# Will this change to a Trainium2 kernel pass its check?

The kernel runs 3 model parts in a row (falcon, hunyuan, whisper) on the 8 cores of one Trainium2 chip. It is written with Tile and Bass and kept as a source tree under src/, which a build step joins into one file. The check builds it, runs it in the instruction-level simulator with the race detector on, and compares the outputs with a reference. The source before the change passes.

## The change

~~~diff
--- a/src/common/order.py
+++ b/src/common/order.py
@@ -1,4 +1,5 @@
 from collections import deque
+from concourse import mybir
 def run(gen):
     for _ in gen:
         pass
@@ -26,6 +27,8 @@
     def finish(self, count=None):
         for _ in range(len(self.queue) if count is None else count):
             run(self.queue.popleft())
+def behind(env, inst, other):
+    env.tc.add_manual_dep(inst.ins, other.ins.name, mybir.DependencyInfo(mybir.DependencyClass.Sync, mybir.DependencyReason.DATA), reason="order")
 def pe_us(columns, matmuls=0):
     return columns / 1950.0 + 0.003 * matmuls
 
--- a/src/falcon/alibi.py
+++ b/src/falcon/alibi.py
@@ -1,3 +1,4 @@
+from src.common.order import behind
 from src.common.types import ACTF, BF, F32
 from src.falcon.config import E, HEADS, K_AUG, T, V_W
 ONES = 1.0019378662109375
@@ -8,7 +9,7 @@
     fill(env.nc.vector, plan.k[E:E + 2, :, :], 1)
     fill(env.nc.gpsimd, plan.q[E:K_AUG, :, :], 0)
     env.nc.gpsimd.memset(plan.v[:, :, :, E:V_W], 1.0)
-def position_rows(env, plan, temp):
+def position_rows(env, plan, temp, other):
     nc = env.nc
     slope = env.tile("f_slope", [1, HEADS], BF, temp)
     env.stream.small(slope[:], env.ins["falcon_slope"][:].unsqueeze(0))
@@ -16,8 +17,9 @@
     q_row = env.tile("f_slope_row", [1, HEADS, T], BF, temp)
     digits = env.tile("f_digits", [1, 2, T], BF, temp)
     for j, pattern in enumerate(([[4, T // 4], [0, 4]], [[0, T // 4], [1, 4]])):
-        nc.gpsimd.iota(digits[:, j, :].rearrange("p (a b) -> p a b", b=4), pattern=pattern, base=0, channel_multiplier=0,
-                       allow_small_or_imprecise_dtypes=True)
+        made = nc.gpsimd.iota(digits[:, j, :].rearrange("p (a b) -> p a b", b=4), pattern=pattern, base=0, channel_multiplier=0,
+                              allow_small_or_imprecise_dtypes=True)
+        behind(env, made, other)
     nc.scalar.copy(slope_f[:], slope[:])
     one = env.tile("f_one_row", [1, T], BF, temp)
     fill(nc.gpsimd, one[:], 1)
--- a/src/falcon/qkv.py
+++ b/src/falcon/qkv.py
@@ -24,5 +24,6 @@
         add_row(env, flat, fold.bv_row[:], 128)
         for k in range(KD):
             nc.tensor.matmul(flat, h[:, k, 128 * j:128 * j + 128], weight(env, "v", k), start=False, stop=k == KD - 1)
-        nc.scalar.copy(plan.v[:, t0 // 128 + j, :, 0:E], ps[:])
+        last = nc.scalar.copy(plan.v[:, t0 // 128 + j, :, 0:E], ps[:])
+    return last
 
--- a/src/falcon/stages.py
+++ b/src/falcon/stages.py
@@ -10,7 +10,7 @@
 from src.falcon.fold import Fold
 from src.falcon.norm1 import Norm1
 from src.falcon.norm2 import Norm2
-from src.falcon.plan import Plan
+from src.falcon.plan import Plan, ffn_loads as plan_loads
 from src.falcon.scores import RowMax
 from src.sbuf_map import ATT, SMALL
 GROUPS = ((0, 1), (1, 1), (2, 2), (4, 2), (6, 2))
@@ -55,9 +55,9 @@
         for g, (i0, n) in enumerate(GROUPS):
             if 0 < g < len(GROUPS) - 1:
                 turn(g + 1)
-            if g == 2:
-                position_rows(env, plan, span.sub(15 * 1024))
-            qkv.project(env, plan, fold, hs[g], 128 * i0, 128 * n, (2, 3, 4, 5, 6))
+            last = qkv.project(env, plan, fold, hs[g], 128 * i0, 128 * n, (2, 3, 4, 5, 6))
+            if g == 1:
+                position_rows(env, plan, span.sub(15 * 1024), last)
         env.stream.done(*[f"f_w{w}{part}" for part in range(2) for w in "qkv"])
     def attention(self, before_mix):
         env, plan, ins = self.env, self.plan, self.env.ins
@@ -91,6 +91,7 @@
     def output(self):
         env, plan = self.env, self.plan
         self.x1 = env.tile("f_x1", [128, D], F32, plan.att.end - D * 4)
+        self.last_down = plan_loads(env.ins)[-1]
         self.norm = Norm2(env, self.own, self.x1, self.gain, self.bias, plan.small, plan.rest.start + 4096)
         mix.project(env, self.all_mix, self.b_o, self.norm, (0, 1, 2, 3))
         self.norm.finish()
@@ -110,6 +111,7 @@
         for q in range(1, 4):
             self.norm.send(q, self.alls[q], mine, 4 + q % 2)
         env.stream.hold(self.alls[3][:])
+        env.stream.side(self.last_down, self.plan.rest.start + 62464)
         env.stream.pump()
         env.fill(8.0)
     def up(self, between):
@@ -129,11 +131,11 @@
         env.filler.add(self.later.products())
         run(first)
     def sum_columns(self):
+        self.env.stream.done(*[f"f_wdn{m}" for m in range(0, MH - 2, 2)])
         run(self.later.sums(slice(0, 2)))
     def close(self):
         env = self.env
-        run(self.later.sums(slice(2, 4)))
-        env.stream.done(*[f"f_wdn{m}" for m in range(0, MH, 2)])
+        yield from self.later.sums(slice(2, 4))
         self.every = env.nc.dram_tensor("falcon_every", [8, 128, D], BF, addr_space="Shared")
         env.exchange.gather(self.every[:, :, :], self.y[:], "R p f -> S R p f", "late")
     def store(self):
--- a/src/hunyuan/cross_kv.py
+++ b/src/hunyuan/cross_kv.py
@@ -13,21 +13,24 @@
     k_mine = env.tile("h_k_mine", [E, MINE, MEM], BF, temp)
     v_mine = env.tile("h_v_mine", [128, 2, MINE, V_W], BF, temp)
     nc.vector.memset(v_mine[:], 1.0)
-    w = env.stream.take("h_wckv")
+    w, norms = env.stream.take("h_wckv"), []
     for j in range(2):
-        part = temp.again_from()
-        turn_all(env, mem_t[:, j, :, :], mem[:, j, :], 128, 128, KM, banks[:1])
+        turn_all(env, mem_t[:, j, :, :], mem[:, j, :], 128, 128, KM, banks[j:j + 1])
         yield 0.6
-        ps = env.bank("h_ckv_ps", [128, 2 * MINE * E], F32, banks[1])
+    for j in range(2):
+        ps = env.bank("h_ckv_ps", [128, 2 * MINE * E], F32, banks[j])
         add_row(env, ps[:], bias[:], 128)
         for k in range(KM):
             nc.tensor.matmul(ps[:], mem_t[:, j, k, :], w[:, k, :], start=False, stop=k == KM - 1)
+        norms.append(env.tile("h_kn", [128, MINE, E], BF, temp))
+        head_norm(env, norms[j][:], [ps[:, 0:MINE * E]], MINE, E, EPS, temp, "h_ck")
+        env.evac.copy(v_mine[:, j, :, 0:E], ps[:, MINE * E:].rearrange("p (h e) -> p h e", h=MINE))
         yield 1.5
-        kn = env.tile("h_kn", [128, MINE, E], BF, part)
-        head_norm(env, kn[:], [ps[:, 0:MINE * E]], MINE, E, EPS, part, "h_ck")
-        env.evac.copy(v_mine[:, j, :, 0:E], ps[:, MINE * E:].rearrange("p (h e) -> p h e", h=MINE))
-        yield 0.0
-        turn_all(env, k_mine[:, :, 128 * j:128 * j + 128], kn[:].rearrange("p h e -> p (h e)"), 128, E, MINE, banks[:1], scale=gain)
-    env.exchange.gather(k_all[:].rearrange("p r h t -> p r (h t)"), k_mine[:].rearrange("p h t -> p (h t)"), stream="side")
-    env.exchange.gather(v_all[:].rearrange("p r j h e -> p r (j h e)"), v_mine[:].rearrange("p j h e -> p (j h e)"), stream="side")
+    def finish():
+        for j, kn in enumerate(norms):
+            turn_all(env, k_mine[:, :, 128 * j:128 * j + 128], kn[:].rearrange("p h e -> p (h e)"), 128, E, MINE, banks[j:j + 1], scale=gain)
+        both = (k_all[:].rearrange("p r h t -> p r (h t)"), v_all[:].rearrange("p r j h e -> p r (j h e)"))
+        mine = (k_mine[:].rearrange("p h t -> p (h t)"), v_mine[:].rearrange("p j h e -> p (j h e)"))
+        env.exchange.run([(out, in_, {"repeat": "R p f -> S p R f"}) for out, in_ in zip(both, mine)], "side")
+    return finish
 
--- a/src/hunyuan/modulate.py
+++ b/src/hunyuan/modulate.py
@@ -7,9 +7,9 @@
     cond = env.tile("h_cond", [KD, 128], BF, temp)
     env.stream.load(cond[:], env.ins["hunyuan_cond"][0, :].rearrange("(k p) -> k p", p=128))
     return cond, row(env, "h_bmod", env.ins["hunyuan_b_mod"], temp)
-def compute(env, cond, bias, temp, banks):
+def condition(env, cond, temp, bank):
     nc = env.nc
-    ps = env.bank("h_cond_ps", [128, KD], BF, banks[0])
+    ps = env.bank("h_cond_ps", [128, KD], BF, bank)
     nc.tensor.transpose(ps[:], cond[:], env.consts.ident[0:KD, 0:KD])
     c = env.tile("h_cond_col", [128, KD], F32, temp)
     th = env.tile("h_tanh", [128, KD], F32, temp)
@@ -18,6 +18,9 @@
     nc.scalar.activation(th[:], c[:], ACTF.Tanh, scale=0.5)
     nc.vector.scalar_tensor_tensor(th[:], th[:], 1.0, c[:], ALU.add, ALU.mult)
     nc.vector.tensor_scalar_mul(s[:], th[:], 0.5)
+    return s
+def compute(env, s, bias, temp, banks):
+    nc = env.nc
     out = env.tile("h_mod_row", [1, WIDTH], F32, temp)
     w = env.stream.take("h_wmod")
     for n in range(3):
--- a/src/hunyuan/stages.py
+++ b/src/hunyuan/stages.py
@@ -32,18 +32,20 @@
         env, keep = self.env, self.keep
         span = temp.sub(6 * 1024)
         temp = temp.sub(temp.left)
+        self.k_all = env.tile("h_k_all", [E, 8, MINE, MEM], BF, keep)
+        self.v_all = env.tile("h_v_all", [128, 8, 2, MINE, V_W], BF, keep)
         g = self.vec[0].turn(self.small, banks[0])
         for n in g:
             env.nc.vector.tensor_scalar_mul(g[n], g[n], ROOT * (SCALE if "q" in n else 1.0))
         self.gain = {n: v[0:E, :] for n, v in g.items()}
-        self.b_up = self.vec[1].turn(self.small, banks[0])["b"]
+        self.b_up = self.vec[1].turn(self.small, banks[1])["b"]
         yield 0.1
-        every = yield from modulate.compute(env, *self.cond, span, banks)
-        self.k_all = env.tile("h_k_all", [E, 8, MINE, MEM], BF, keep)
-        self.v_all = env.tile("h_v_all", [128, 8, 2, MINE, V_W], BF, keep)
+        silu = modulate.condition(env, self.cond[0], span, banks[0])
+        self.finish_kv = yield from cross_kv.run(env, *self.text, self.gain["ckn"], self.k_all, self.v_all, temp, banks)
+        every = yield from modulate.compute(env, silu, self.cond[1], span, banks)
         self.mod_at = every, keep.sub(keep.left), span
-        yield from cross_kv.run(env, *self.text, self.gain["ckn"], self.k_all, self.v_all, temp.again(), banks)
     def modulation(self, bank):
+        self.finish_kv()
         self.mod, self.gates = modulate.fetch(self.env, *self.mod_at, bank)
     def attention_input(self, x):
         env, ins, temp = self.env, self.env.ins, self.map.tail.again()
@@ -57,7 +59,7 @@
                 yield lambda: ex.gather(mine[:], "R p k t -> S p k R t")
         norm_turn(env, mine, x, EPS, self.mod[1], self.mod[0], temp, "h_n1", (0, 1), 6.0, opened)
         env.stream.hold(self.h[:])
-    def projections(self):
+    def projections(self, between):
         env, nc, span = self.env, self.env.nc, self.map.qkv.again()
         q, k = (env.tile(n, [128, MINE, T], BF, span) for n in ("h_q", "h_k"))
         v = env.tile("h_v", [128, TILES, MINE, V_W], BF, span)
@@ -70,15 +72,16 @@
         project = qkv.Project(env, self.h, self.rows[0], (self.gain["qn"], self.gain["kn"]), q, k, v, self.map.exps)
         ps = project.multiply(0, (0, 1, 2, 3), 4)
         for pair in range(qkv.PAIRS):
+            if pair == 0:
+                between()
             n = project.norm(pair, ps)
             if pair + 1 < qkv.PAIRS:
                 ps = project.multiply(pair + 1, (0, 1, 2, 3), 4)
             else:
                 env.stream.done("h_wqkv")
-                env.fill(3.0)
             project.turn(pair, n, (5, 6))
         self.att = SelfAttention(env, q, k, v, self.map.pads.again(), self.map.exps)
-    def attention(self):
+    def attention(self, whisper):
         env, att, mixes, all_mix, span = self.env, self.att, self.mixes, self.all_mix, self.map.late_x.again()
         self.x1, self.xb_at = env.tile("h_x1", [OWN, D], F32, span), span.take(D * 2)
         self.xb = env.tile("h_xb", [OWN, D], BF, self.xb_at)
@@ -90,14 +93,19 @@
                 att.turn(head, mixes[head][:], 6)
                 ex.all_to_all(mixes[head][:])
         run(att.row_max(0, (0, 2)))
-        env.fill(2.0)
+        env.fill(1.5)
         att.max_rows(0, 6)
+        env.fill(1.0)
         merge(att.head(0, (2,), (4, 5)), att.row_max(1, (0,)), 1)
-        att.max_rows(1, 7)
+        att.max_rows(1, 6)
         close(0)
         run(att.head(1, (0, 2), (4, 5)))
-        env.fill(1.0)
+        env.fill(0.5)
         close(1)
+        env.filler.finish()
+        whisper.make_room()
+        whisper.fetch()
+        env.filler.add(whisper.before((6, 7)))
         self.project_mix(all_mix)
     def project_mix(self, all_mix):
         env, nc, x, gate = self.env, self.env.nc, self.x, self.gates[0]
@@ -111,7 +119,6 @@
         for r in range(8):
             for n in range(3):
                 add(r, 0, n, False)
-        env.fill(2.0)
         for n, (at, width) in enumerate(BLOCKS3):
             for r in range(8):
                 add(r, 1, n, r == 7)
@@ -124,6 +131,7 @@
         env, nc = self.env, self.env.nc
         span = self.map.cross.again()
         env.stream.side(self.w_up0, self.map.qkv.start)
+        env.fill(2.0)
         b_cq, b_co, self.b_down = self.late_rows
         x_t, mix_t = (env.tile(n, [128, KD, OWN], BF, span) for n in ("h_xt", "h_mixt"))
         q_t = env.tile("h_cq", [128, HEADS, OWN], BF, span)
--- a/src/sbuf_map.py
+++ b/src/sbuf_map.py
@@ -31,7 +31,7 @@
         assert self.b_down.end <= self.tail.start
         self.audio = at(w, SMALL + HALL - 2560, "cross keys and values")
         self.audio_w = at(w + SMALL + HALL, 8192, "w_ck"), at(work.end - 8192, 8192, "w_cv")
-        self.frames_t = self.audio.end, self.mem.start + 5120
+        self.frames_t = self.audio.end, self.late_x.start + 11264
         self.next = at(p0, 10752, "rows for the next layer")
         self.more = at(p0 + 10752, HALL, "the other rows, gathered")
         self.more_hid = at(self.audio.end, 2560 + 8192, "hidden of the other rows")
--- a/src/schedule.py
+++ b/src/schedule.py
@@ -22,7 +22,7 @@
         env.consts = Consts(env, sbuf_map.const)
         env.exchange, env.evac, env.filler = Exchange(env), Evac(env), Fill()
         env.stream = Stream(env, sbuf_map.ring)
-        env.stream.plan(falcon_plan.qkv_loads(ins) + falcon_plan.out_loads(ins) + falcon_plan.ffn_loads(ins))
+        env.stream.plan(falcon_plan.qkv_loads(ins) + falcon_plan.out_loads(ins) + falcon_plan.ffn_loads(ins)[:-1])
         env.stream.plan(hunyuan_plan.loads(ins) + whisper_plan.loads(ins))
         layers(env, sbuf_map)
 def layers(env, sbuf_map):
@@ -40,13 +40,9 @@
     whisper.fetch_vectors()
     hunyuan.attention_input(falcon.y[0:OWN, 0:D])
     env.filler.finish()
-    falcon.sum_columns()
-    hunyuan.projections()
-    falcon.close()
-    whisper.make_room()
-    whisper.fetch()
-    env.filler.add(whisper.before((6, 7)))
-    hunyuan.attention()
+    hunyuan.projections(falcon.sum_columns)
+    env.filler.add(falcon.close())
+    hunyuan.attention(whisper)
     hunyuan.cross_attention()
     hunyuan.norm3()
     x_at = sbuf_map.hand.start + D * 2
--- a/src/whisper/cross.py
+++ b/src/whisper/cross.py
@@ -2,18 +2,21 @@
 from src.whisper.config import E, HALF, HEADS, K_AUG, MEM, R_TILES, T, V_W
 from src.whisper.self_attn import normalize
 QUARTER = MEM // 4
-def attend(env, q_t, k_t, v, mix, span, triple, turn_bank, pair, out_bank):
+def attend(env, q_t, k_t, v, mix, span, pairs, turn_bank, pair, out_bank):
     nc, c = env.nc, env.consts
-    low, inv = (env.tile(n, [T, HEADS], F32, span) for n in ("w_clow", "w_cinv"))
+    inv = env.tile("w_cinv", [T, HEADS], F32, span)
+    low, low2 = env.tile("w_clow", [T, HEADS], F32, span), env.tile("w_clow2", [T, HEADS, 2], F32, span)
     pad = env.tile("w_pad", [T, HEADS, K_AUG], BF, span)
     nc.gpsimd.memset(pad[:], 0.0)
     for i in range(HEADS):
-        ps = env.bank("w_cs_ps", [T, 4, 512], F32, triple)
-        for n in range(4):
-            part = slice(QUARTER * (n % 2), QUARTER * (n % 2) + QUARTER)
-            nc.tensor.matmul(ps[:, n, 0:QUARTER], q_t[0:E, i, :], k_t[0:E, n // 2, i, part], start=True, stop=True)
-        nc.vector.tensor_reduce(low[:, i:i + 1], ps[:, :, 0:QUARTER], AX.XY, ALU.max, negate=True)
-        env.fill(1.0)
+        for half in range(2):
+            ps = env.bank("w_cs_ps", [T, 2, 512], F32, pairs[half])
+            for n in range(2):
+                nc.tensor.matmul(ps[:, n, 0:QUARTER], q_t[0:E, i, :], k_t[0:E, half, i, QUARTER * n:QUARTER * n + QUARTER], start=True, stop=True)
+            nc.vector.reduce_max(low2[:, i, half:half + 1], ps[:, :, 0:QUARTER], axis=AX.XY)
+        if i:
+            env.fill(0.5)
+    nc.vector.tensor_reduce(low[:], low2[:], AX.X, ALU.max, negate=True)
     nc.vector.tensor_copy(pad[:, :, E], low[:])
     nc.vector.tensor_tensor(pad[:, :, E + 1], low[:], pad[:, :, E], ALU.subtract)
     ps = env.bank("w_m_ps", [128, HEADS, T], F32, turn_bank)
--- a/src/whisper/cross_kv.py
+++ b/src/whisper/cross_kv.py
@@ -10,28 +10,30 @@
     mems, turned = {}, {}
     def fetch(j):
         if j < tiles:
-            mems[j] = env.tile("w_mem", [128, D], BF, mem_at[j % 2])
+            mems[j] = env.tile("w_mem", [128, D], BF, mem_at[j % len(mem_at)])
             env.stream.load(mems[j][:], ins["whisper_mem"][128 * j:128 * j + 128, :])
-    def turn(j):
+    def turn(j, part):
         if j < tiles:
-            turned[j] = env.tile("w_mem_t", [128, KD, 128], BF, mem_t_at[j % 2])
-            turn_all(env, turned[j], mems[j], 128, 128, KD, banks[0:1])
-            fetch(j + 2)
-    fetch(0)
-    fetch(1)
-    yield 0.3
-    turn(0)
-    yield 0.7
+            if not part:
+                turned[j] = env.tile("w_mem_t", [128, KD, 128], BF, mem_t_at[j % 2])
+            k = slice(5 * part, 5 * part + 5)
+            turn_all(env, turned[j][:, k, :], mems[j][:, 640 * part:], 128, 128, 5, banks[0:1])
+            if part:
+                fetch(j + len(mem_at))
+    for j in range(len(mem_at)):
+        fetch(j)
+    turn(0, 0)
+    yield 0.4
+    turn(0, 1)
+    yield 0.4
     for j in range(tiles):
-        turn(j + 1)
-        yield 0.7
         mem_t, cols = turned[j], slice(128 * j, 128 * j + 128)
         ps = env.bank("w_cv_ps", [128, G], F32, banks[1])
         add_row(env, ps[:], b_cv[:], 128)
         for k in range(KD):
             nc.tensor.matmul(ps[:], mem_t[:, k, :], w_cv[:, k, :], start=False, stop=k == KD - 1)
         env.evac.copy(v[:, j, :, 0:E], ps[:].rearrange("p (h e) -> p h e", h=HEADS))
-        yield 1.7
+        yield 2.0
         for c, (at, width) in enumerate(CHUNKS):
             ps = env.bank("w_ck_ps", [128, 128], F32, banks[c % 2])
             for k in range(KD):
@@ -39,7 +41,12 @@
             for i in range(width // E):
                 p = slice(E * i, E * i + E)
                 env.evac.affine(k_t[0:E, 0, at // E + i, cols], ps[p, :], 1.0, b_ck[p, c:c + 1])
-            yield 0.7
+            yield 0.9
+            if c == 1:
+                turn(j + 1, 0)
+                yield 0.4
+        turn(j + 1, 1)
+        yield 0.4
 def swap(env, k_t, v):
     half = R_TILES // 2
     k, frames = k_t[0:E, :, :, :].rearrange("p s h r -> p s (h r)"), "p j h e -> p (j h e)"
--- a/src/whisper/stages.py
+++ b/src/whisper/stages.py
@@ -28,7 +28,7 @@
         b_ck = env.tile("w_bck", [128, 3], F32, self.keep)
         env.nc.vector.tensor_copy(b_ck[:, 0:2], two["b"])
         env.nc.vector.tensor_copy(b_ck[:, 2:3], one["b"])
-        yield from cross_kv.run(env, self.b_cv, b_ck[:], self.k_t, self.v, (mem, mem + 2560), self.map.frames_t, banks)
+        yield from cross_kv.run(env, self.b_cv, b_ck[:], self.k_t, self.v, (mem, mem + 2560, mem + 5120), self.map.frames_t, banks)
     def run(self, x, y_at, quiet):
         env, ins, nc, cols = self.env, self.env.ins, self.env.nc, self.cols
         keep, span, temp = self.map.small3.again(), self.map.rows3.again(), self.map.temp3
@@ -49,7 +49,7 @@
         self_attn.to_rows(env, q_t, ps[0], SCALE, t, 3)
         self_attn.to_rows(env, k_t, ps[1], 1.0, t, 4)
         env.evac.copy(v[:, :, 0:E], ps[2][:].rearrange("p (h e) -> p h e", h=HEADS))
-        env.fill(2.0)
+        env.fill(0.5)
         self_attn.attend(env, q_t, k_t, v, mix, t, (5, 3, 4))
         t = temp.again()
         every = wide.gather_mix(env, mix, t, 4)
@@ -64,7 +64,7 @@
         self_attn.to_rows(env, q_t, ps[0], SCALE, t, 4)
         env.fill(1.0)
         quiet()
-        cross.attend(env, q_t, self.k_t, self.v, mix, t, 0, 4, (0, 1), 5)
+        cross.attend(env, q_t, self.k_t, self.v, mix, t, (0, 2), 4, (0, 1), 5)
         t = temp.again()
         every = wide.gather_mix(env, mix, t, 4)
         env.fill(5.0)
~~~

## Review

No result has been printed yet. The change moves Whisper's audio frames, gathers, stream loads and filler work. Where does src/sbuf_map.py place the regions named late_x, mem, audio, frames_t, hand, cross and qkv, and what are their sizes?

~~~text
$ cat -n src/sbuf_map.py | sed -n '1,70p'
1	from src.common.arena import Span
2	from src.falcon.ffn import RECVS, SENDS, SLOT
3	TOTAL = 212736
4	CONST, RING, HAND, KEEP = 2560, 57 * 1024, 5632, 27 * 1024
5	SMALL, ATT = 10 * 1024, 25088
6	HALL = 16896
7	X1 = 8192
8	class SbufMap:
9	    def __init__(self):
10	        span = Span(0, TOTAL, "sbuf")
11	        self.const, self.ring = span.sub(CONST, "constants"), span.sub(RING, "ring")
12	        self.hand = span.sub(HAND, "hand-over")
13	        self.keep = span.sub(KEEP, "kept")
14	        self.work = work = span.sub(span.left, "work")
15	        w, rest = work.start, work.start + SMALL + ATT
16	        assert ATT == HALL + X1
17	        def at(start, size, name):
18	            assert start + size <= work.end, name
19	            return Span(start, size, name)
20	        self.hall = at(w + SMALL, HALL, "h of all tokens")
21	        self.late_x = at(rest, 16384, "x1, xb and rows")
22	        p0 = rest + 16384
23	        quarter = (SENDS + RECVS) * SLOT // 4
24	        self.exps = at(p0, quarter, "P of head 0"), at(p0 + 2 * quarter, quarter, "P of head 1")
25	        self.pads = at(p0 + quarter, quarter, "self attention")
26	        self.mem = at(p0 + 3 * quarter, quarter, "audio frames")
27	        self.qkv = at(p0 + 4 * quarter, 14592, "q, k, v and mix")
28	        self.b_down = at(self.qkv.end, 3072, "row of w_down")
29	        self.tail = at(work.end - 12288, 12288, "rows and first norm")
30	        self.cross = at(p0, 3 * quarter, "cross attention")
31	        assert self.b_down.end <= self.tail.start
32	        self.audio = at(w, SMALL + HALL - 2560, "cross keys and values")
33	        self.audio_w = at(w + SMALL + HALL, 8192, "w_ck"), at(work.end - 8192, 8192, "w_cv")
34	        self.frames_t = self.audio.end, self.mem.start + 5120
35	        self.next = at(p0, 10752, "rows for the next layer")
36	        self.more = at(p0 + 10752, HALL, "the other rows, gathered")
37	        self.more_hid = at(self.audio.end, 2560 + 8192, "hidden of the other rows")
38	        self.small3 = at(self.keep.start, 8192 + 5760, "third layer's small tiles")
39	        self.rows3 = at(self.mem.start, quarter, "third layer's rows")
40	        self.temp3 = self.tail
~~~

The map puts late_x at rest for 16384 bytes, mem at p0 plus three quarters, and audio from w; frames_t takes audio.end and an offset that the change moves into late_x. The constants of Hunyuan and Whisper are not yet shown. Which values do src/hunyuan/config.py and src/whisper/config.py set?

~~~text
$ grep -rnE '^[A-Z_0-9, ]+ = ' src
src/hunyuan/config.py:2:T, D, HID = 768, 1408, 6144
src/hunyuan/config.py:3:OWN, TILES = OWN2, 6
src/hunyuan/config.py:4:HEADS, E = 16, 88
src/hunyuan/config.py:5:MINE = 2
src/hunyuan/config.py:6:KD, MH = D // 128, HID // 8 // 128
src/hunyuan/config.py:7:MEM, MEM_D = 256, 1024
src/hunyuan/config.py:8:KM = MEM_D // 128
src/hunyuan/config.py:9:EPS = 1e-6
src/hunyuan/config.py:10:SCALE = 0.106600358
src/hunyuan/config.py:11:ROOT = float(E) ** 0.5
src/hunyuan/config.py:12:N4 = D // 4
src/hunyuan/config.py:13:BLOCKS3 = ((0, 512), (512, 512), (1024, 384))
src/hunyuan/config.py:14:CHUNKS = ((0, 3), (3, 3), (6, 3), (9, 2))
src/hunyuan/config.py:15:M_ROW = 96
src/hunyuan/config.py:16:V_W = E + 2
src/hunyuan/modulate.py:4:WIDTH = 6 * D // 8
src/hunyuan/modulate.py:5:PART = WIDTH // 3
src/hunyuan/plan.py:4:SPEC = {
src/hunyuan/self_attn.py:4:HALF = T // 2
src/hunyuan/ffn.py:43:ALL_CHUNKS = ((0, D // 128),)
src/hunyuan/qkv.py:6:QK = 2 * MINE * E
src/hunyuan/qkv.py:7:PAIRS = 3
src/sbuf_map.py:3:TOTAL = 212736
src/sbuf_map.py:4:CONST, RING, HAND, KEEP = 2560, 57 * 1024, 5632, 27 * 1024
src/sbuf_map.py:5:SMALL, ATT = 10 * 1024, 25088
src/sbuf_map.py:6:HALL = 16896
src/sbuf_map.py:7:X1 = 8192
src/whisper/cross.py:4:QUARTER = MEM // 4
src/whisper/config.py:1:T, D, HID = 96, 1280, 5120
src/whisper/config.py:2:HEADS, E = 5, 64
src/whisper/config.py:3:G = HEADS * E
src/whisper/config.py:4:KD, MH = D // 128, HID // 8 // 128
src/whisper/config.py:5:MEM = 1536
src/whisper/config.py:6:R_TILES = MEM // 128
src/whisper/config.py:7:HALF = MEM // 2
src/whisper/config.py:8:EPS = 1e-5
src/whisper/config.py:9:SCALE = 0.125
src/whisper/config.py:10:N4 = D // 4
src/whisper/config.py:11:CHUNKS = ((0, 128), (128, 128), (256, 64))
src/whisper/config.py:12:K_AUG = 66
(84 lines in all)
~~~

The map left the order of stages open. In which order does src/schedule.py call the stages of the three layers?

~~~text
$ cat -n src/schedule.py | sed -n '1,75p'
1	from src.common.arena import Arena
2	from src.common.consts import Consts
3	from src.common.env import Env
4	from src.common.evac import Evac
5	from src.common.exchange import Exchange
6	from src.common.order import Fill
7	from src.common.stream import Stream
8	from src.common.types import BF, ENG
9	from src.falcon import plan as falcon_plan
10	from src.falcon.stages import Falcon
11	from src.hunyuan import plan as hunyuan_plan
12	from src.hunyuan.config import D, OWN
13	from src.hunyuan.stages import Hunyuan
14	from src.sbuf_map import SbufMap
15	from src.whisper import plan as whisper_plan
16	from src.whisper.config import D as WD, T as WT
17	from src.whisper.stages import Whisper
18	def run(tc, ins, outs):
19	    pools = tc.sbuf_pool(name="sbuf", bufs=1), tc.psum_pool(name="psum", bufs=1)
20	    with pools[0] as sbuf, pools[1] as psum, tc.manual_schedule(engines={ENG.SP, ENG.PE, ENG.Pool}):
21	        env, sbuf_map = Env(tc, ins, outs, Arena(sbuf, psum)), SbufMap()
22	        env.consts = Consts(env, sbuf_map.const)
23	        env.exchange, env.evac, env.filler = Exchange(env), Evac(env), Fill()
24	        env.stream = Stream(env, sbuf_map.ring)
25	        env.stream.plan(falcon_plan.qkv_loads(ins) + falcon_plan.out_loads(ins) + falcon_plan.ffn_loads(ins))
26	        env.stream.plan(hunyuan_plan.loads(ins) + whisper_plan.loads(ins))
27	        layers(env, sbuf_map)
28	def layers(env, sbuf_map):
29	    falcon, hunyuan, whisper = Falcon(env, sbuf_map), Hunyuan(env, sbuf_map), Whisper(env, sbuf_map)
30	    falcon.projections()
31	    falcon.attention(hunyuan.fetch)
32	    env.filler.add(hunyuan.before(sbuf_map.hall.again(), (6, 7)))
33	    falcon.output()
34	    falcon.send()
35	    def between():
36	        env.filler.finish()
37	        hunyuan.modulation(6)
38	    falcon.up(between)
39	    falcon.down_first(sbuf_map.hand.again())
40	    whisper.fetch_vectors()
41	    hunyuan.attention_input(falcon.y[0:OWN, 0:D])
42	    env.filler.finish()
43	    falcon.sum_columns()
44	    hunyuan.projections()
45	    falcon.close()
46	    whisper.make_room()
47	    whisper.fetch()
48	    env.filler.add(whisper.before((6, 7)))
49	    hunyuan.attention()
50	    hunyuan.cross_attention()
51	    hunyuan.norm3()
52	    x_at = sbuf_map.hand.start + D * 2
53	    x = env.tile("w_x", [WT, WD], BF, x_at)
54	    hunyuan.feed_next(x[:])
55	    env.fill(4.0)
56	    whisper.run(x, x_at, falcon.store)
57	    env.filler.finish()
58	    hunyuan.store()
~~~

Which spans do Hunyuan's fetch and projections tiles take?

~~~text
$ cat -n src/hunyuan/stages.py | sed -n '1,80p'
1	from contextlib import contextmanager
2	from src.common.arena import Span
3	from src.common.ffn import until_sent
4	from src.common.norms import inv_sqrt, norm_turn, normalize
5	from src.common.order import merge, run
6	from src.common.owners import BLOCKS, MORE, NEXT, rows_in_order
7	from src.common.turn import turn_all
8	from src.common.types import ALU, BF, F32
9	from src.common.vectors import Columns, add_row, row, rows_of
10	from src.hunyuan import cross, cross_kv, modulate, plan, qkv
11	from src.hunyuan.config import (BLOCKS3, CHUNKS, D, E, EPS, HEADS, KD, M_ROW, MEM, MH, MINE, N4, OWN, ROOT, SCALE, T,
12	                                TILES, V_W)
13	from src.hunyuan.ffn import ALL_CHUNKS, Part
14	from src.hunyuan.self_attn import SelfAttention
15	class Hunyuan:
16	    def __init__(self, env, sbuf_map):
17	        self.env, self.map = env, sbuf_map
18	        keep = sbuf_map.keep.again()
19	        self.small = keep.sub(1024)
20	        self.keep = keep.sub(keep.left)
21	    def fetch(self, temp):
22	        env, ins = self.env, self.env.ins
23	        w_mod, w_ckv = plan.loads_before(ins)
24	        env.stream.side(w_ckv, temp)
25	        self.text = cross_kv.inputs(env, temp)
26	        self.cond = modulate.inputs(env, temp)
27	        self.w_up0 = plan.up_loads(ins)[0]
28	        self.vec = (Columns(env, "h_gain", [(n, ins[f"hunyuan_g_{n}"], E) for n in ("qn", "kn", "cqn", "ckn")], self.small),
29	                    Columns(env, "h_bup", [("b", ins["hunyuan_b_up"], 128)], self.small))
30	        env.stream.side(w_mod, self.keep.start)
31	    def before(self, temp, banks):
32	        env, keep = self.env, self.keep
33	        span = temp.sub(6 * 1024)
34	        temp = temp.sub(temp.left)
35	        g = self.vec[0].turn(self.small, banks[0])
36	        for n in g:
37	            env.nc.vector.tensor_scalar_mul(g[n], g[n], ROOT * (SCALE if "q" in n else 1.0))
38	        self.gain = {n: v[0:E, :] for n, v in g.items()}
39	        self.b_up = self.vec[1].turn(self.small, banks[0])["b"]
40	        yield 0.1
41	        every = yield from modulate.compute(env, *self.cond, span, banks)
42	        self.k_all = env.tile("h_k_all", [E, 8, MINE, MEM], BF, keep)
43	        self.v_all = env.tile("h_v_all", [128, 8, 2, MINE, V_W], BF, keep)
44	        self.mod_at = every, keep.sub(keep.left), span
45	        yield from cross_kv.run(env, *self.text, self.gain["ckn"], self.k_all, self.v_all, temp.again(), banks)
46	    def modulation(self, bank):
47	        self.mod, self.gates = modulate.fetch(self.env, *self.mod_at, bank)
48	    def attention_input(self, x):
49	        env, ins, temp = self.env, self.env.ins, self.map.tail.again()
50	        self.x = x
51	        self.rows = rows_of(env, "h_bqkv", [ins[f"hunyuan_b_{n}"] for n in "qkv"], temp), row(env, "h_bo", ins["hunyuan_b_o"], temp)
52	        mine = env.tile("h_ht", [128, KD, OWN], BF, temp)
53	        self.h = env.tile("h_hall", [128, KD, T], BF, self.map.hall.start)
54	        @contextmanager
55	        def opened():
56	            with env.exchange.open(self.h[:].rearrange("p k (r t) -> p k r t", t=OWN)) as ex:
57	                yield lambda: ex.gather(mine[:], "R p k t -> S p k R t")
58	        norm_turn(env, mine, x, EPS, self.mod[1], self.mod[0], temp, "h_n1", (0, 1), 6.0, opened)
59	        env.stream.hold(self.h[:])
60	    def projections(self):
61	        env, nc, span = self.env, self.env.nc, self.map.qkv.again()
62	        q, k = (env.tile(n, [128, MINE, T], BF, span) for n in ("h_q", "h_k"))
63	        v = env.tile("h_v", [128, TILES, MINE, V_W], BF, span)
64	        self.mixes = [env.tile("h_mix", [E, 8, OWN], BF, span) for _ in range(MINE)]
65	        self.all_mix = [env.tile("h_all_mix", [E, 8, OWN], BF, span) for _ in range(MINE)]
66	        nc.gpsimd.memset(q[64:128, :, :], 0.0)
67	        nc.gpsimd.memset(k[64:128, :, :], 0.0)
68	        nc.gpsimd.memset(k[M_ROW:M_ROW + 2, :, :], 1.0)
69	        nc.gpsimd.memset(v[:, :, :, E:V_W], 1.0)
70	        project = qkv.Project(env, self.h, self.rows[0], (self.gain["qn"], self.gain["kn"]), q, k, v, self.map.exps)
71	        ps = project.multiply(0, (0, 1, 2, 3), 4)
72	        for pair in range(qkv.PAIRS):
73	            n = project.norm(pair, ps)
74	            if pair + 1 < qkv.PAIRS:
75	                ps = project.multiply(pair + 1, (0, 1, 2, 3), 4)
76	            else:
77	                env.stream.done("h_wqkv")
78	                env.fill(3.0)
79	            project.turn(pair, n, (5, 6))
80	        self.att = SelfAttention(env, q, k, v, self.map.pads.again(), self.map.exps)
~~~

Hunyuan's later stages are still unread. What do attention, project_mix and cross_attention in src/hunyuan/stages.py place and load?

~~~text
$ cat -n src/hunyuan/stages.py | sed -n '80,159p'
80	        self.att = SelfAttention(env, q, k, v, self.map.pads.again(), self.map.exps)
81	    def attention(self):
82	        env, att, mixes, all_mix, span = self.env, self.att, self.mixes, self.all_mix, self.map.late_x.again()
83	        self.x1, self.xb_at = env.tile("h_x1", [OWN, D], F32, span), span.take(D * 2)
84	        self.xb = env.tile("h_xb", [OWN, D], BF, self.xb_at)
85	        b_cq, b_co = (row(env, f"h_b{n}", env.ins[f"hunyuan_b_{n}"], span) for n in ("cq", "co"))
86	        self.late_rows = b_cq, b_co, row(env, "h_bdown", env.ins["hunyuan_b_down"], self.map.b_down.again())
87	        def close(head):
88	            with env.exchange.open(all_mix[head][:]) as ex:
89	                run(att.pending)
90	                att.turn(head, mixes[head][:], 6)
91	                ex.all_to_all(mixes[head][:])
92	        run(att.row_max(0, (0, 2)))
93	        env.fill(2.0)
94	        att.max_rows(0, 6)
95	        merge(att.head(0, (2,), (4, 5)), att.row_max(1, (0,)), 1)
96	        att.max_rows(1, 7)
97	        close(0)
98	        run(att.head(1, (0, 2), (4, 5)))
99	        env.fill(1.0)
100	        close(1)
101	        self.project_mix(all_mix)
102	    def project_mix(self, all_mix):
103	        env, nc, x, gate = self.env, self.env.nc, self.x, self.gates[0]
104	        temp = env.tile("h_gated", [OWN, D], F32, self.map.qkv.start)
105	        ps = [env.bank("h_y_ps", [OWN, width], F32, b) for b, (_, width) in enumerate(BLOCKS3)]
106	        def add(r, i, n, stop):
107	            at, width = BLOCKS3[n]
108	            nc.tensor.matmul(ps[n][:], all_mix[i][:, r, :], env.stream.take(f"h_wo{r}")[:, i, at:at + width], start=False, stop=stop)
109	        for n, (at, width) in enumerate(BLOCKS3):
110	            add_row(env, ps[n][:], self.rows[1][:, at:at + width], OWN)
111	        for r in range(8):
112	            for n in range(3):
113	                add(r, 0, n, False)
114	        env.fill(2.0)
115	        for n, (at, width) in enumerate(BLOCKS3):
116	            for r in range(8):
117	                add(r, 1, n, r == 7)
118	            c = slice(at, at + width)
119	            nc.vector.tensor_tensor(temp[:, c], ps[n][:], gate[:, c], ALU.mult)
120	            nc.vector.tensor_tensor(self.xb[:, c], temp[:, c], x[:, c], ALU.add)
121	            nc.gpsimd.tensor_tensor(self.x1[:, c], temp[:, c], x[:, c], ALU.add)
122	        env.stream.done(*[f"h_wo{r}" for r in range(8)])
123	    def cross_attention(self):
124	        env, nc = self.env, self.env.nc
125	        span = self.map.cross.again()
126	        env.stream.side(self.w_up0, self.map.qkv.start)
127	        b_cq, b_co, self.b_down = self.late_rows
128	        x_t, mix_t = (env.tile(n, [128, KD, OWN], BF, span) for n in ("h_xt", "h_mixt"))
129	        q_t = env.tile("h_cq", [128, HEADS, OWN], BF, span)
130	        mix = env.tile("h_cmix", [OWN, HEADS, E], BF, span)
131	        self.stats = env.tile("h_n3_st", [OWN, 3, 6], F32, span)
132	        temp = span.sub(15 * 1024)
133	        for k0, count in ((0, 4), (4, 4), (8, 3)):
134	            turn_all(env, x_t[:, k0:k0 + count, :], self.xb[:, 128 * k0:], OWN, 128, count, (4, 5))
135	        cross.queries(env, x_t, b_cq, self.gain["cqn"], q_t, temp.again(), (0, 1, 2, 3), (4, 5))
136	        att = cross.Attend(env, q_t, self.k_all, self.v_all, mix, temp.again())
137	        flat, done = mix[:].rearrange("p h e -> p (h e)"), 0
138	        att.scores(0, 0)
139	        for g in range(HEADS // 4):
140	            if g + 1 < HEADS // 4:
141	                att.scores(g + 1, 2 * ((g + 1) % 2))
142	            env.fill(1.5)
143	            att.sums(g, 4, 5)
144	            upto = (g + 1) * N4 // 128
145	            turn_all(env, mix_t[:, done:upto, :], flat[:, 128 * done:], OWN, 128, upto - done, (4,))
146	            done = upto
147	        def take(n, ps):
148	            at, width = BLOCKS3[n]
149	            c = slice(at, at + width)
150	            nc.vector.tensor_tensor(self.x1[:, c], ps, self.x1[:, c], ALU.add)
151	            nc.vector.bn_stats(self.stats[:, n, :], self.x1[:, c])
152	        names = [f"h_wco{k}" for k in range(KD)]
153	        cross.output(env, mix_t, lambda k: env.stream.take(names[k])[:, 0, :], b_co, names, take, (0, 1, 2))
154	    def norm3(self):
155	        env, nc, span = self.env, self.env.nc, Span(self.map.qkv.start + 8448, 6144)
156	        temp = self.map.mem.again()
157	        self.next_t = env.tile("h_next_t", [128, KD, NEXT], BF, span)
158	        self.more_t = env.tile("h_more_t", [128, KD, MORE], BF, span)
159	        self.x_more = env.tile("h_x_more", [MORE, D], F32, self.map.late_x.start + D * 6)
~~~

Placement by address passes through the Arena, not yet read. How does src/common/arena.py place overlapping tiles?

~~~text
$ cat -n src/common/arena.py | sed -n '1,60p'
1	from math import prod
2	from src.common.types import size_of
3	ALIGN = 32
4	BANK = 2048
5	def bytes_of(shape, dtype):
6	    return prod(shape[1:]) * size_of(dtype)
7	class Span:
8	    def __init__(self, start, size, name="span"):
9	        self.start, self.end, self.at, self.name = start, start + size, start, name
10	    def take(self, size):
11	        at = self.at
12	        self.at += -(-size // ALIGN) * ALIGN
13	        assert self.at <= self.end, f"{self.name}: {self.at - self.end} bytes too many"
14	        return at
15	    def sub(self, size, name=None):
16	        return Span(self.take(size), size, name or self.name)
17	    def again(self):
18	        return Span(self.start, self.end - self.start, self.name)
19	    def again_from(self):
20	        return Span(self.at, self.end - self.at, self.name)
21	    @property
22	    def left(self):
23	        return self.end - self.at
24	class Arena:
25	    def __init__(self, sbuf, psum):
26	        self.sbuf, self.psum = sbuf, psum
27	    def tile(self, name, shape, dtype, at):
28	        if isinstance(at, Span):
29	            at = at.take(bytes_of(shape, dtype))
30	        return self.sbuf.tile(list(shape), dtype, name=name, offset=at)
31	    def bank(self, name, shape, dtype, bank):
32	        return self.psum.tile(list(shape), dtype, name=name, offset=bank * BANK)
~~~

The diff adds behind to src/common/order.py beside Fill. How do merge and Fill.finish consume generators?

~~~text
$ cat -n src/common/order.py | sed -n '1,50p'
1	from collections import deque
2	def run(gen):
3	    for _ in gen:
4	        pass
5	def merge(main, other, ahead=0):
6	    gens = [other] * ahead + [main]
7	    for g in gens:
8	        next(g, None)
9	    live = [main, other]
10	    while live:
11	        for g in list(live):
12	            if next(g, live) is live:
13	                live.remove(g)
14	class Fill:
15	    def __init__(self):
16	        self.queue = deque()
17	    def add(self, gen):
18	        self.queue.append(gen)
19	    def fill(self, us):
20	        while self.queue and us > 0:
21	            took = next(self.queue[0], None)
22	            if took is None:
23	                self.queue.popleft()
24	            else:
25	                us -= took
26	    def finish(self, count=None):
27	        for _ in range(len(self.queue) if count is None else count):
28	            run(self.queue.popleft())
29	def pe_us(columns, matmuls=0):
30	    return columns / 1950.0 + 0.003 * matmuls
~~~

The order lines show that filler.finish ends falcon.close before make_room. The hazards now are frames_t[1] at late_x plus 11264 against h_bco, and h_x_more there. Which shape and type do row tiles in src/common/vectors.py get?

~~~text
$ grep -rnE '.*' src/common/vectors.py
1:from src.common.types import BF, F32
2:class Columns:
3:    def __init__(self, env, name, entries, temp):
4:        self.env, self.name, self.entries = env, name, entries
5:        self.counts = [v.shape[0] // w for _, v, w in entries]
6:        self.total = sum(self.counts)
7:        assert self.total <= 128
8:        self.raw = env.tile(name + "_raw", [self.total, 128], BF, temp)
9:        if any(w < 128 for _, _, w in entries):
10:            env.nc.gpsimd.memset(self.raw[:], 0.0)
11:        at = 0
12:        for (_, v, w), n in zip(entries, self.counts):
13:            env.stream.small(self.raw[at:at + n, 0:w], v[:].rearrange("(k p) -> k p", p=w))
14:            at += n
15:    def turn(self, span, bank):
16:        env, nc = self.env, self.env.nc
17:        out = env.tile(self.name + "_col", [128, self.total], F32, span)
18:        ps = env.bank(self.name + "_ps", [128, self.total], BF, bank)
19:        nc.tensor.transpose(ps[:], self.raw[:], env.consts.ident[0:self.total, 0:self.total])
20:        nc.vector.tensor_copy(out[:], ps[:])
21:        at, views = 0, {}
22:        for (key, _, _), n in zip(self.entries, self.counts):
23:            views[key] = out[:, at:at + n]
24:            at += n
25:        return views
26:def row(env, name, v, span):
27:    n = v.shape[0]
28:    t = env.tile(name, [1, n], BF, span)
29:    env.stream.small(t[:], v[:].unsqueeze(0))
30:    return t
31:def rows_of(env, name, vs, span):
32:    t = env.tile(name, [1, sum(v.shape[0] for v in vs)], BF, span)
33:    at = 0
34:    for v in vs:
35:        env.stream.small(t[:, at:at + v.shape[0]], v[:].unsqueeze(0))
36:        at += v.shape[0]
37:    return t
38:def spread(env, name, v, p, span):
39:    n = v.shape[0]
40:    t = env.tile(name, [p, n], BF, span)
(44 lines in all)
~~~

In the printed tiles h_x1 takes 5632 bytes, h_xb 2816 and two rows of D follow. Where is b_co last read in src/hunyuan/cross.py, and is the filler stepped between?

~~~text
$ cat -n src/hunyuan/cross.py | sed -n '1,66p'
1	from src.common.norms import head_norm
2	from src.common.order import run
3	from src.common.softmax import weigh
4	from src.common.turn import turn_all
5	from src.common.types import ACTF, ALU, AX, BF, F32
6	from src.common.vectors import add_row
7	from src.hunyuan.config import BLOCKS3, D, E, EPS, HEADS, KD, MEM, N4, OWN, V_W
8	class Dense:
9	    def __init__(self, env, weight, bias, blocks, banks):
10	        self.env, self.weight, self.blocks = env, weight, blocks
11	        self.ps = [env.bank("h_y_ps", [OWN, width], F32, b) for b, (_, width) in zip(banks, blocks)]
12	        for ps, (at, width) in zip(self.ps, blocks):
13	            add_row(env, ps[:], bias[:, at:at + width], OWN)
14	    def add(self, n, k, lhs, stop):
15	        at, width = self.blocks[n]
16	        self.env.nc.tensor.matmul(self.ps[n][:], lhs, self.weight(k)[:, at:at + width], start=False, stop=stop)
17	def queries(env, x_t, bias, gain, q_t, span, banks, turn_banks):
18	    names = [f"h_wcq{k}" for k in range(KD)]
19	    dense = Dense(env, lambda k: env.stream.take(names[k])[:, 0, :], bias, [(N4 * n, N4) for n in range(4)], banks)
20	    qn = env.tile("h_cqn", [OWN, HEADS, E], BF, span)
21	    for half in range(2):
22	        for k in range(KD):
23	            for n in (2 * half, 2 * half + 1):
24	                dense.add(n, k, x_t[:, k, :], k == KD - 1)
25	            if half:
26	                env.stream.done(names[k])
27	        head_norm(env, qn[:, 8 * half:8 * half + 8, :], [dense.ps[n][:] for n in (2 * half, 2 * half + 1)], 4, E, EPS, span.sub(3328), "h_cq")
28	    for half in range(2):
29	        env.fill(2.5)
30	        h = slice(8 * half, 8 * half + 8)
31	        turn_all(env, q_t[:, h, :], qn[:, h, :].rearrange("p h e -> p (h e)"), OWN, E, 8, turn_banks[half:half + 1], scale=gain)
32	class Attend:
33	    def __init__(self, env, q_t, k_all, v_all, mix, span):
34	        self.env, self.q_t, self.k_all, self.v_all, self.mix = env, q_t, k_all, v_all, mix
35	        self.low, self.inv = (env.tile(n, [OWN, HEADS], F32, span) for n in ("h_clow", "h_cinv"))
36	        self.p = env.tile("h_cp", [OWN, HEADS, MEM], BF, span)
37	        self.p_t = env.tile("h_cpt", [128, HEADS, 2, OWN], BF, span)
38	    def scores(self, g, bank):
39	        env, nc = self.env, self.env.nc
40	        ps = env.bank("h_cs_ps", [OWN, 4, MEM], F32, bank)
41	        for i in range(4):
42	            h = 4 * g + i
43	            nc.tensor.matmul(ps[:, i, :], self.q_t[0:E, h, :], self.k_all[:, h // 2, h % 2, :], start=True, stop=True)
44	        nc.vector.tensor_reduce(self.low[:, 4 * g:4 * g + 4], ps[:], AX.X, ALU.max, negate=True)
45	        for i in range(4):
46	            h = 4 * g + i
47	            nc.scalar.activation(self.p[:, h, :], ps[:, i, :], ACTF.Exp, bias=self.low[:, h:h + 1])
48	    def sums(self, g, turn_bank, out_bank):
49	        env, h = self.env, slice(4 * g, 4 * g + 4)
50	        turn_all(env, self.p_t[:, h, :, :].rearrange("p h j t -> p (h j) t"), self.p[:, h, :].rearrange("p h r -> p (h r)"), OWN, 128, 8, [turn_bank])
51	        run(weigh(env, lambda h: [((j, h), self.p_t[:, h, j, :]) for j in range(2)],
52	                  lambda jh: self.v_all[:, jh[1] // 2, jh[0], jh[1] % 2, 0:E + 1], h, E, self.mix[:, h, :], self.inv[:, h], out_bank))
53	def output(env, mix_t, weight, bias, names, take, banks):
54	    dense = Dense(env, weight, bias, BLOCKS3, banks)
55	    early = KD - 3
56	    for k in range(early):
57	        for n in range(3):
58	            dense.add(n, k, mix_t[:, k, :], False)
59	        env.stream.done(names[k])
60	    for n in range(3):
61	        for k in range(early, KD):
62	            dense.add(n, k, mix_t[:, k, :], k == KD - 1)
63	        take(n, dense.ps[n][:])
64	    env.stream.done(*names[early:])
65	    assert HEADS * E == D
~~~

Lines show that rows are BF16 of n elements, so h_bco lies at late_x plus 11264 to 14080, under all of frames_t[1] (2560 bytes), and cross.output reads it at Dense. Whether the Tile library refuses, waits or blocks when a tile is placed over one that is read later is open. Which file and lines under docs/ describe offset tiles whose bytes meet?

~~~text
$ grep -rnE '(offset=N|offset=.*tile|share bytes|same bytes|meets? .*bytes|tile\(.*offset)' docs
(library or docs, not printed)
~~~

The grep pointed to docs/trainium-docs/programming-models/02-tile.md lines 48 to 64: placed tiles may overlap, and a first write waits for the earlier tiles' users. Do these lines say what happens when an old tile's read stands in the program after the new tile's write?

~~~text
$ cat -n docs/trainium-docs/programming-models/02-tile.md | sed -n '46,66p'
(library or docs, not printed)
~~~

Only in part: by line 48 the first write to a tile placed by offset waits for the last use of every tile that was written before it on those bytes, and line 62 names a deadlock stop for a single instruction whose input tile and output tile share bytes. The filler decides whether turned[1] is written before Dense reads h_bco. What does src/whisper/cross_kv.py yield before its second turn, and how many microseconds are due?

~~~text
$ cat -n src/whisper/cross_kv.py | sed -n '1,62p'
1	from src.common.turn import turn_all
2	from src.common.types import BF, F32
3	from src.common.vectors import add_row
4	from src.whisper.config import CHUNKS, D, E, G, HEADS, KD, R_TILES
5	def run(env, b_cv, b_ck, k_t, v, mem_at, mem_t_at, banks):
6	    nc, ins, tiles = env.nc, env.ins, R_TILES // 2
7	    nc.gpsimd.memset(k_t[E:E + 2, :, :, :], 1.0)
8	    nc.gpsimd.memset(v[:], 1.0)
9	    w_ck, w_cv = env.stream.take("w_wck"), env.stream.take("w_wcv")
10	    mems, turned = {}, {}
11	    def fetch(j):
12	        if j < tiles:
13	            mems[j] = env.tile("w_mem", [128, D], BF, mem_at[j % 2])
14	            env.stream.load(mems[j][:], ins["whisper_mem"][128 * j:128 * j + 128, :])
15	    def turn(j):
16	        if j < tiles:
17	            turned[j] = env.tile("w_mem_t", [128, KD, 128], BF, mem_t_at[j % 2])
18	            turn_all(env, turned[j], mems[j], 128, 128, KD, banks[0:1])
19	            fetch(j + 2)
20	    fetch(0)
21	    fetch(1)
22	    yield 0.3
23	    turn(0)
24	    yield 0.7
25	    for j in range(tiles):
26	        turn(j + 1)
27	        yield 0.7
28	        mem_t, cols = turned[j], slice(128 * j, 128 * j + 128)
29	        ps = env.bank("w_cv_ps", [128, G], F32, banks[1])
30	        add_row(env, ps[:], b_cv[:], 128)
31	        for k in range(KD):
32	            nc.tensor.matmul(ps[:], mem_t[:, k, :], w_cv[:, k, :], start=False, stop=k == KD - 1)
33	        env.evac.copy(v[:, j, :, 0:E], ps[:].rearrange("p (h e) -> p h e", h=HEADS))
34	        yield 1.7
35	        for c, (at, width) in enumerate(CHUNKS):
36	            ps = env.bank("w_ck_ps", [128, 128], F32, banks[c % 2])
37	            for k in range(KD):
38	                nc.tensor.matmul(ps[0:width, :], w_ck[:, k, at:at + width], mem_t[:, k, :], start=k == 0, stop=k == KD - 1)
39	            for i in range(width // E):
40	                p = slice(E * i, E * i + E)
41	                env.evac.affine(k_t[0:E, 0, at // E + i, cols], ps[p, :], 1.0, b_ck[p, c:c + 1])
42	            yield 0.7
43	def swap(env, k_t, v):
44	    half = R_TILES // 2
45	    k, frames = k_t[0:E, :, :, :].rearrange("p s h r -> p s (h r)"), "p j h e -> p (j h e)"
46	    env.exchange.swap_pair([(k[:, 1, :], k[:, 0, :]), (v[:, half:, :, :].rearrange(frames), v[:, 0:half, :, :].rearrange(frames))], "pair")
~~~

Lines 26 to 42 with the diff put turn(1) early in the filler. The x_more tile at late_x plus 8448 and Whisper's third frame at mem plus 5120 stay open. Which temporaries do norm3 and feed_next in src/hunyuan/stages.py put there, and do filler steps run between them?

~~~text
$ cat -n src/hunyuan/stages.py | sed -n '154,212p'
154	    def norm3(self):
155	        env, nc, span = self.env, self.env.nc, Span(self.map.qkv.start + 8448, 6144)
156	        temp = self.map.mem.again()
157	        self.next_t = env.tile("h_next_t", [128, KD, NEXT], BF, span)
158	        self.more_t = env.tile("h_more_t", [128, KD, MORE], BF, span)
159	        self.x_more = env.tile("h_x_more", [MORE, D], F32, self.map.late_x.start + D * 6)
160	        mv, inv = env.tile("h_n3_mv", [OWN, 2], F32, temp), env.tile("h_n3_inv", [OWN, 1], F32, temp)
161	        xn = env.tile("h_n3_xn", [OWN, D], BF, temp)
162	        nc.vector.bn_aggr(mv[:], self.stats[:])
163	        inv_sqrt(env, inv[:], mv[:, 1:2], EPS, temp, "h_n3")
164	        normalize(env, xn[:], self.x1[:], mv[:, 0:1], inv[:])
165	        env.fill(5.0)
166	        parts = [env.bank("h_n3_ps", [128, 6, OWN], BF, b) for b in (4, 5)]
167	        for k in range(KD):
168	            nc.tensor.transpose(parts[k // 6][:, k % 6, :], xn[:, 128 * k:128 * k + 128], env.consts.ident[0:OWN, 0:OWN])
169	        def modulate_part(dst, t0, n):
170	            for k in range(KD):
171	                c = slice(k, k + 1)
172	                env.evac.affine(dst[:, k, :], parts[k // 6][:, k % 6, t0:t0 + n], self.mod[4][:, c], self.mod[3][:, c])
173	        self.part = Part(env, "h_next", NEXT, self.x1, self.gates[1])
174	        with self.part.opened(self.map.next.again()) as send:
175	            modulate_part(self.next_t, 0, NEXT)
176	            send(self.next_t)
177	        modulate_part(self.more_t, NEXT, MORE)
178	        nc.gpsimd.dma_start(out=self.x_more[:], in_=self.x1[NEXT:OWN, :])
179	    def feed_next(self, x):
180	        env, part, span = self.env, self.part, self.map.next.again()
181	        span.take(part.bytes)
182	        part.y = self.y_next = env.tile("h_y_next", [NEXT, D], BF, self.map.hand.start)
183	        self.y_more = env.tile("h_y_more", [MORE, D], BF, self.xb_at)
184	        self.more = Part(env, "h_more", MORE, self.x_more, self.gates[1], self.y_more)
185	        with self.more.opened(self.map.more.again(), "late") as send:
186	            send(self.more_t)
187	        env.fill(4.0)
188	        run(part.up(self.b_up, 1, span, (0, 1, 2)))
189	        down = part.down(self.late_rows[2], ALL_CHUNKS, span.sub(MH * 4 * NEXT * 8), span, (0, 1, 2), (3, 4, 5), early=True)
190	        run(until_sent(down))
191	        env.filler.add(self.feed_more(self.map.more_hid.again()))
192	        env.fill(4.0)
193	        with env.exchange.open(x) as ex:
194	            run(down)
195	            ex.gather(self.y_next[:, 0:x.shape[1]], "R p f -> S (R p) f")
196	    def feed_more(self, span):
197	        env = self.env
198	        yield from self.more.up(self.b_up, 2, span, (6, 7), last=True)
199	        yield from self.more.down(self.late_rows[2], CHUNKS, self.map.next.again(), span, (6, 7), (6, 7), "late")
200	        env.stream.done(*[f"h_wdn{m}" for m in range(0, MH, 2)])
201	        self.every = env.nc.dram_tensor("hunyuan_every", [8, OWN, D], BF, addr_space="Shared")
202	        env.exchange.run([(self.every[:, 0:NEXT, :], self.y_next[:], {"repeat": "R p f -> S R p f"}),
203	                          (self.every[:, NEXT:OWN, :], self.y_more[:], {"repeat": "R p f -> S R p f"})], "late")
204	    def store(self):
205	        for block in BLOCKS[0:2]:
206	            dst, src = rows_in_order(self.every, *block, D)(self.env.outs[1])
207	            self.env.nc.sync.dma_start(out=dst, in_=src)
~~~

The new frames_t[1], late_x+11264 to +13824, lies under h_bco, late_x+11264 to +14080, which the PE reads after the filler's second turn. What does the check say?

## Verdict

1. The change moves frames_t[1] from mem+5120 to late_x+11264, moves the last down load to a side load, delays Falcon's sums, merges two gathers and reorders h_ckv.
2. Before, w_mem_t[1] lay in mem, apart from late_x. Now h_x1 (5632), h_xb (2816) and h_bcq (2816) end at 11264; h_bco fills 11264 to 14080. w_mem_t[1] fills 11264 to 13824.
3. h_bco is read by add_row in Dense in cross.output. Ahead of it stand fills of 2.0, 2.5 twice and 1.5 four times. turn(1,0) is reached after 0.4+0.4+2.0+0.9+0.9 = 4.6. The Tile page makes the first write wait for the old tile's last use. PE is manually scheduled, so its matmuls on w_mem_t[1] stand ahead of that add_row and wait for the copy: a cycle. This weighs most.
4. h_n3_xn starts at mem+64 and, at 2816 bytes, meets w_mem[4] at mem+2560; turn(4,1) likely comes after its transposes, a likely second cycle.
5. Open: arguments of add_manual_dep, semaphore counts of the merged gather, banks in h_ckv and whisper cross.

Forecast: deadlock.

## The check

~~~text
tile_stack_falcon_hunyuan_whisper.py: 46 modules, 1938 lines
E   concourse.bass_interp.DeadlockException: Deadlock detected!
E   Tile f_h2t_2174 (needed by I-2194, InstTensorCopy from src/common/evac.py:16) is waiting for a slot of tag 'offset=116736 bytes=1024 bufs=1 align_bytes=32' of pool 'sbuf' (bufs=1); live tiles on the bytes of that tag's free slots: h_kn_2094, h_kn_2128.
E   Tile turn_ps_2226 (needed by I-2227, InstMatmult from src/common/turn.py:6) is waiting for a slot of tag 'offset=8192 bytes=2048 bufs=1 align_bytes=32' of pool 'psum' (bufs=1); all of that tag's slots are held by turn_ps_2177.
E   Tile f_h2t_2200 (needed by I-2220, InstTensorCopy from src/common/evac.py:15) is waiting for a slot of tag 'offset=117760 bytes=1024 bufs=1 align_bytes=32' of pool 'sbuf' (bufs=1); live tiles on the bytes of that tag's free slots: h_kn_2128.
E   If the tiles on a line above must be live at the same time, raise bufs= for their tag or give some of them another tag.
E   If tiles on the same bytes must be live at the same time, give one of them other bytes, for example with offset= or a larger ring window.
Core 0 deadlocked waiting for tile slot f_h2t_2174 (space=SB, bytes=131072, tag=Some("offset=116736 bytes=1024 bufs=1 align_bytes=32_sbuf_95")) in I-2194
Core 0 deadlocked waiting for tile slot turn_ps_2226 (space=PSUM, bytes=262144, tag=Some("offset=8192 bytes=2048 bufs=1 align_bytes=32_psum_98")) in I-2227
Core 0 deadlocked waiting for tile slot f_h2t_2200 (space=SB, bytes=131072, tag=Some("offset=117760 bytes=1024 bufs=1 align_bytes=32_sbuf_95")) in I-2220
(cores stuck: [0]; every core's waits and its program are in check.log)
1 failed
~~~

## Finding the cause

The check stopped at the build: the first writes of f_h2t wait for h_kn's bytes. Span mine is att.start+12288 = 116736, and hall also starts at att.start. Where does src/hunyuan/cross_kv.py place its tiles from temp, in what order and size?

~~~text
$ cat -n src/hunyuan/cross_kv.py | sed -n '1,45p'
1	from src.common.norms import head_norm
2	from src.common.turn import turn_all
3	from src.common.types import BF, F32
4	from src.common.vectors import add_row, rows_of
5	from src.hunyuan.config import E, EPS, KM, MEM, MEM_D, MINE, V_W
6	def inputs(env, temp):
7	    mem = env.tile("h_mem", [128, 2, MEM_D], BF, temp)
8	    env.stream.load(mem[:], env.ins["hunyuan_mem"][:, :].rearrange("(j p) c -> p j c", p=128))
9	    return mem, rows_of(env, "h_bckv", [env.ins["hunyuan_b_ck"], env.ins["hunyuan_b_cv"]], temp)
10	def run(env, mem, bias, gain, k_all, v_all, temp, banks):
11	    nc = env.nc
12	    mem_t = env.tile("h_mem_t", [128, 2, KM, 128], BF, temp)
13	    k_mine = env.tile("h_k_mine", [E, MINE, MEM], BF, temp)
14	    v_mine = env.tile("h_v_mine", [128, 2, MINE, V_W], BF, temp)
15	    nc.vector.memset(v_mine[:], 1.0)
16	    w, norms = env.stream.take("h_wckv"), []
17	    for j in range(2):
18	        turn_all(env, mem_t[:, j, :, :], mem[:, j, :], 128, 128, KM, banks[j:j + 1])
19	        yield 0.6
20	    for j in range(2):
21	        ps = env.bank("h_ckv_ps", [128, 2 * MINE * E], F32, banks[j])
22	        add_row(env, ps[:], bias[:], 128)
23	        for k in range(KM):
24	            nc.tensor.matmul(ps[:], mem_t[:, j, k, :], w[:, k, :], start=False, stop=k == KM - 1)
25	        norms.append(env.tile("h_kn", [128, MINE, E], BF, temp))
26	        head_norm(env, norms[j][:], [ps[:, 0:MINE * E]], MINE, E, EPS, temp, "h_ck")
27	        env.evac.copy(v_mine[:, j, :, 0:E], ps[:, MINE * E:].rearrange("p (h e) -> p h e", h=MINE))
28	        yield 1.5
29	    def finish():
30	        for j, kn in enumerate(norms):
31	            turn_all(env, k_mine[:, :, 128 * j:128 * j + 128], kn[:].rearrange("p h e -> p (h e)"), 128, E, MINE, banks[j:j + 1], scale=gain)
32	        both = (k_all[:].rearrange("p r h t -> p r (h t)"), v_all[:].rearrange("p r j h e -> p r (j h e)"))
33	        mine = (k_mine[:].rearrange("p h t -> p (h t)"), v_mine[:].rearrange("p j h e -> p (j h e)"))
34	        env.exchange.run([(out, in_, {"repeat": "R p f -> S p R f"}) for out, in_ in zip(both, mine)], "side")
35	    return finish
~~~

head_norm takes temporaries from the same span. Which shapes and how many bytes does head_norm in src/common/norms.py take?

~~~text
$ grep -rnE '.*' src/common/norms.py
1:from contextlib import nullcontext
2:from concourse import mybir
3:from src.common.types import ALU, AX, BF, F32
4:def inv_sqrt(env, out, in_, eps, span, name):
5:    nc, shape = env.nc, list(in_.shape)
6:    v, half, a = (env.tile(name + n, shape, F32, span) for n in ("_v", "_h", "_a"))
7:    nc.vector.tensor_scalar_add(v[:], in_, eps)
8:    bits = a[:].bitcast(mybir.dt.int32)
9:    nc.vector.tensor_scalar(bits, v[:].bitcast(mybir.dt.int32), 1, None, ALU.logical_shift_right)
10:    nc.vector.tensor_scalar(half[:], in_, eps, -0.5, ALU.add, ALU.mult)
11:    nc.vector.tensor_scalar(out.bitcast(mybir.dt.int32), bits, -1.0, float(0x5F3759DF), ALU.mult, ALU.add)
12:    for _ in range(3):
13:        if shape[1] == 1:
14:            nc.vector.scalar_tensor_tensor(a[:], out, half[:], out, ALU.mult, ALU.mult)
15:        else:
16:            nc.vector.tensor_tensor(a[:], out, out, ALU.mult)
17:            nc.vector.tensor_tensor(a[:], a[:], half[:], ALU.mult)
18:        nc.vector.scalar_tensor_tensor(out, a[:], 1.5, out, ALU.add, ALU.mult)
19:def row_stats(env, x, eps, span, name):
20:    nc, (p, width) = env.nc, x.shape
21:    parts = next(n for n in range(-(-width // 512), 9) if width % n == 0)
22:    step = width // parts
23:    stats = env.tile(name + "_st", [p, parts, 6], F32, span)
24:    mv = env.tile(name + "_mv", [p, 2], F32, span)
25:    for c in range(parts):
26:        nc.vector.bn_stats(stats[:, c, :], x[:, c * step:(c + 1) * step])
27:    nc.vector.bn_aggr(mv[:], stats[:])
28:    inv = env.tile(name + "_inv", [p, 1], F32, span)
29:    inv_sqrt(env, inv[:], mv[:, 1:2], eps, span, name)
30:    return mv[:, 0:1], inv[:]
31:def normalize(env, out, x, mean, inv):
32:    env.nc.vector.tensor_scalar(out, x, mean, inv, ALU.subtract, ALU.mult)
33:def head_norm(env, out, xs, heads, width, eps, span, name):
34:    nc, p, every = env.nc, xs[0].shape[0], heads * len(xs)
35:    sq = env.tile(name + "_sq", [p, every, width], F32, span)
36:    total, inv = (env.tile(name + n, [p, every], F32, span) for n in ("_sum", "_inv"))
37:    views = [x.rearrange("p (h e) -> p h e", h=heads) for x in xs]
38:    for j, x in enumerate(views):
39:        nc.scalar.square(sq[:, heads * j:heads * j + heads, :], x)
40:    nc.vector.reduce_sum(total[:], sq[:], axis=AX.X)
(62 lines in all)
~~~

Both halves of h_kn now stay live until modulation calls finish_kv. Which tiles does src/hunyuan/modulate.py leave in the 6144-byte span, and which bytes of it does fetch use later?

~~~text
$ cat -n src/hunyuan/modulate.py | sed -n '1,60p'
1	from src.common.types import ACTF, ALU, BF, F32
2	from src.common.vectors import add_row, row
3	from src.hunyuan.config import D, KD, OWN
4	WIDTH = 6 * D // 8
5	PART = WIDTH // 3
6	def inputs(env, temp):
7	    cond = env.tile("h_cond", [KD, 128], BF, temp)
8	    env.stream.load(cond[:], env.ins["hunyuan_cond"][0, :].rearrange("(k p) -> k p", p=128))
9	    return cond, row(env, "h_bmod", env.ins["hunyuan_b_mod"], temp)
10	def condition(env, cond, temp, bank):
11	    nc = env.nc
12	    ps = env.bank("h_cond_ps", [128, KD], BF, bank)
13	    nc.tensor.transpose(ps[:], cond[:], env.consts.ident[0:KD, 0:KD])
14	    c = env.tile("h_cond_col", [128, KD], F32, temp)
15	    th = env.tile("h_tanh", [128, KD], F32, temp)
16	    s = env.tile("h_silu", [128, KD], BF, temp)
17	    nc.vector.tensor_copy(c[:], ps[:])
18	    nc.scalar.activation(th[:], c[:], ACTF.Tanh, scale=0.5)
19	    nc.vector.scalar_tensor_tensor(th[:], th[:], 1.0, c[:], ALU.add, ALU.mult)
20	    nc.vector.tensor_scalar_mul(s[:], th[:], 0.5)
21	    return s
22	def compute(env, s, bias, temp, banks):
23	    nc = env.nc
24	    out = env.tile("h_mod_row", [1, WIDTH], F32, temp)
25	    w = env.stream.take("h_wmod")
26	    for n in range(3):
27	        c = slice(PART * n, PART * n + PART)
28	        ps = env.bank("h_mod_ps", [1, PART], F32, banks[n % len(banks)])
29	        add_row(env, ps[:], bias[:, c], 1)
30	        for k in range(KD):
31	            nc.tensor.matmul(ps[:], s[:, k:k + 1], w[:, k, c], start=False, stop=k == KD - 1)
32	        env.evac.copy(out[:, c], ps[:])
33	        yield 2.2
34	    mine = nc.dram_tensor("h_mod_mine", [WIDTH], F32)
35	    every = nc.dram_tensor("h_mod_all", [6 * D], F32)
36	    nc.gpsimd.dma_start(out=mine[:].unsqueeze(0), in_=out[:])
37	    env.exchange.gather(every[:], mine[:], "R e -> S (R e)", "side")
38	    return every
39	def fetch(env, every, span, temp, bank):
40	    nc = env.nc
41	    raw = env.tile("h_mod_raw", [6 * KD, 128], F32, temp)
42	    nc.gpsimd.dma_start(out=raw[:], in_=every[:].rearrange("(k p) -> k p", p=128))
43	    cols = env.tile("h_mod_col", [128, 6 * KD], F32, span)
44	    ps = env.bank("h_mod_turn", [128, 6 * KD], F32, bank)
45	    nc.tensor.transpose(ps[:], raw[:], env.consts.ident32[0:6 * KD, 0:6 * KD])
46	    nc.vector.tensor_copy(cols[:], ps[:])
47	    for j in (1, 4):
48	        nc.vector.tensor_scalar_add(cols[:, KD * j:KD * j + KD], cols[:, KD * j:KD * j + KD], 1.0)
49	    gates = []
50	    for j in (2, 5):
51	        g = env.tile(f"h_gate{j}", [OWN, D], F32, span)
52	        nc.gpsimd.dma_start(out=g[:], in_=every[D * j:D * j + D].unsqueeze(0).broadcast_to([OWN, D]))
53	        gates.append(g)
54	    part = {j: cols[:, KD * j:KD * j + KD] for j in range(6)}
55	    return part, gates
~~~

Lines 12 to 25 and head_norm place h_kn in temp, which starts at 104448+6144 = 110592. The 6144-byte span holds h_cond_col to h_mod_raw: 64+64+32+4224+512 = 4896 bytes by modulate.py. Which other callers of cross_kv.run, modulate.compute and f_h2t does src/ have?

~~~text
$ grep -rnE 'cross_kv\.run|modulate\.(condition|compute|fetch)|f_h2t|mod_at|finish_kv' src
src/hunyuan/stages.py:43:        silu = modulate.condition(env, self.cond[0], span, banks[0])
src/hunyuan/stages.py:44:        self.finish_kv = yield from cross_kv.run(env, *self.text, self.gain["ckn"], self.k_all, self.v_all, temp, banks)
src/hunyuan/stages.py:45:        every = yield from modulate.compute(env, silu, self.cond[1], span, banks)
src/hunyuan/stages.py:46:        self.mod_at = every, keep.sub(keep.left), span
src/hunyuan/stages.py:48:        self.finish_kv()
src/hunyuan/stages.py:49:        self.mod, self.gates = modulate.fetch(self.env, *self.mod_at, bank)
src/whisper/stages.py:31:        yield from cross_kv.run(env, self.b_cv, b_ck[:], self.k_t, self.v, (mem, mem + 2560, mem + 5120), self.map.frames_t, banks)
src/falcon/norm2.py:27:        mine = env.tile("f_h2t", [128, KD, PIECE], BF, span)
~~~

How does src/falcon/norm2.py place f_h2t in the span mine?

~~~text
$ cat -n src/falcon/norm2.py | sed -n '1,60p'
1	from src.common.norms import inv_sqrt
2	from src.common.turn import turn_rows
3	from src.common.types import ALU, BF, F32
4	from src.falcon.config import D, EPS, KD, PIECE
5	class Norm2:
6	    def __init__(self, env, own, x1, gain, bias, small, span):
7	        self.env, self.own, self.x1, self.gain, self.bias, self.small = env, own, x1, gain, bias, small
8	        self.stats = env.tile("f_n2_st", [128, 4, 6], F32, small)
9	        self.mv = env.tile("f_n2_mv", [128, 2], F32, small)
10	        self.inv = env.tile("f_n2_inv", [128, 1], F32, small)
11	        self.h = env.tile("f_h2", [128, D], BF, span)
12	    def take(self, n, ps):
13	        nc, c = self.env.nc, slice(512 * n, 512 * n + 512)
14	        nc.vector.tensor_tensor(self.x1[:, c], ps, self.own[:, c], ALU.add)
15	        nc.vector.bn_stats(self.stats[:, n, :], self.x1[:, c])
16	    def finish(self):
17	        env, nc = self.env, self.env.nc
18	        nc.vector.bn_aggr(self.mv[:], self.stats[:])
19	        inv_sqrt(env, self.inv[:], self.mv[:, 1:2], EPS, self.small, "f_n2")
20	        for n in range(4):
21	            c = slice(512 * n, 512 * n + 512)
22	            nc.vector.tensor_scalar(self.h[:, c], self.x1[:, c], self.mv[:, 0:1], self.inv[:], ALU.subtract, ALU.mult)
23	            nc.vector.tensor_tensor(self.h[:, c], self.h[:, c], self.gain[:, c], ALU.mult)
24	            nc.vector.tensor_tensor(self.h[:, c], self.h[:, c], self.bias[:, c], ALU.add)
25	    def send(self, piece, everyone, span, bank):
26	        env = self.env
27	        mine = env.tile("f_h2t", [128, KD, PIECE], BF, span)
28	        with env.exchange.open(everyone[:].rearrange("p r k t -> p r (k t)")) as ex:
29	            turn_rows(env, mine[:], self.h, PIECE * piece, PIECE, 128, KD, bank)
30	            ex.gather(mine[:].rearrange("p k t -> p (k t)"))
~~~

Norm2.send puts each f_h2t in the span mine, and the grep shows one caller of Hunyuan's cross_kv.run, which holds both spans. The patch moves h_kn into the 6144-byte span. Does the build get past f_h2t, and does it then stop elsewhere, for example at h_bco?

The message names f_h2t at 116736 and 117760, waiting for h_kn. Hunyuan's temp starts at 110592; h_mem_t 4096, h_k_mine 1024 and h_v_mine 736 (720 rounded up to 32) end at 116448, so the first 352-byte h_kn reaches 116800. After 704+5*32 bytes of head_norm the second lies at 117664 to 118016. Falcon.send places f_h2t from att.start+12288 = 116736. The change keeps both h_kn live until finish(), which modulation calls in the between of falcon.up, after send. PE is manually ordered: the transposes that read h_kn stand behind f_h2t's exchange and the up matmuls, so f_h2t's copies wait for h_kn and h_kn waits for them. The line "norms.append(...)" with temp and the late finish set it off.

~~~diff
--- a/src/hunyuan/cross_kv.py
+++ b/src/hunyuan/cross_kv.py
@@ -7,7 +7,7 @@
     mem = env.tile("h_mem", [128, 2, MEM_D], BF, temp)
     env.stream.load(mem[:], env.ins["hunyuan_mem"][:, :].rearrange("(j p) c -> p j c", p=128))
     return mem, rows_of(env, "h_bckv", [env.ins["hunyuan_b_ck"], env.ins["hunyuan_b_cv"]], temp)
-def run(env, mem, bias, gain, k_all, v_all, temp, banks):
+def run(env, mem, bias, gain, k_all, v_all, temp, kn_at, banks):
     nc = env.nc
     mem_t = env.tile("h_mem_t", [128, 2, KM, 128], BF, temp)
     k_mine = env.tile("h_k_mine", [E, MINE, MEM], BF, temp)
@@ -22,7 +22,7 @@
         add_row(env, ps[:], bias[:], 128)
         for k in range(KM):
             nc.tensor.matmul(ps[:], mem_t[:, j, k, :], w[:, k, :], start=False, stop=k == KM - 1)
-        norms.append(env.tile("h_kn", [128, MINE, E], BF, temp))
+        norms.append(env.tile("h_kn", [128, MINE, E], BF, kn_at))
         head_norm(env, norms[j][:], [ps[:, 0:MINE * E]], MINE, E, EPS, temp, "h_ck")
         env.evac.copy(v_mine[:, j, :, 0:E], ps[:, MINE * E:].rearrange("p (h e) -> p h e", h=MINE))
         yield 1.5
--- a/src/hunyuan/stages.py
+++ b/src/hunyuan/stages.py
@@ -41,7 +41,7 @@
         self.b_up = self.vec[1].turn(self.small, banks[1])["b"]
         yield 0.1
         silu = modulate.condition(env, self.cond[0], span, banks[0])
-        self.finish_kv = yield from cross_kv.run(env, *self.text, self.gain["ckn"], self.k_all, self.v_all, temp, banks)
+        self.finish_kv = yield from cross_kv.run(env, *self.text, self.gain["ckn"], self.k_all, self.v_all, temp, span, banks)
         every = yield from modulate.compute(env, silu, self.cond[1], span, banks)
         self.mod_at = every, keep.sub(keep.left), span
     def modulation(self, bank):
~~~

The f_h2t cycle should go: both h_kn lie in the 6144-byte span, which needs 160+704+4224+512 = 5600 bytes. The check likely still stops at the build, with w_mem_t waiting for h_bco's bytes, and perhaps with h_n3_xn waiting for w_mem.

~~~text
tile_stack_falcon_hunyuan_whisper.py: 46 modules, 1938 lines
E   concourse.bass_interp.DeadlockException: Deadlock detected!
E   Tile w_ck_ps_4702 (needed by I-4703, InstMatmult from src/whisper/cross_kv.py:40) is waiting for a slot of tag 'offset=12288 bytes=2048 bufs=1 align_bytes=32' of pool 'psum' (bufs=1); all of that tag's slots are held by turn_ps_4695.
E   Tile w_mem_t_4694 (needed by I-4701, InstTensorCopy from src/common/evac.py:15) is waiting for a slot of tag 'offset=140800 bytes=2560 bufs=1 align_bytes=32' of pool 'sbuf' (bufs=1); live tiles on the bytes of that tag's free slots: h_bco_3997.
E   Tile w_mem_4731 (needed by I-4732, InstDMACopy from src/common/stream.py:44) is waiting for a slot of tag 'offset=176128 bytes=2560 bufs=1 align_bytes=32' of pool 'sbuf' (bufs=1); all of that tag's slots are held by w_mem_4501.
E   If the tiles on a line above must be live at the same time, raise bufs= for their tag or give some of them another tag.
E   If tiles on the same bytes must be live at the same time, give one of them other bytes, for example with offset= or a larger ring window.
Core 0 deadlocked waiting for tile slot w_ck_ps_4702 (space=PSUM, bytes=262144, tag=Some("offset=12288 bytes=2048 bufs=1 align_bytes=32_psum_98")) in I-4703
Core 0 deadlocked waiting for tile slot w_mem_t_4694 (space=SB, bytes=327680, tag=Some("offset=140800 bytes=2560 bufs=1 align_bytes=32_sbuf_95")) in I-4701
Core 0 deadlocked waiting for tile slot w_mem_4731 (space=SB, bytes=327680, tag=Some("offset=176128 bytes=2560 bufs=1 align_bytes=32_sbuf_95")) in I-4732
(cores stuck: [0]; every core's waits and its program are in check.log)
1 failed
~~~

Yes: the build passed f_h2t and stopped at w_mem_t, 140800 = late_x+11264, held by h_bco. late_x has 2304 bytes beyond h_bco and h_x_more, fewer than 2560; the span in norm3 past h_more_t may be free. Who places tiles in map.qkv, late_x, mem or tail?

~~~text
$ grep -rnE 'map\.(qkv|late_x|mem|tail|frames_t|temp3|b_down|cross|next|more)|def up_loads|Load\(|h_wup' src
src/hunyuan/stages.py:51:        env, ins, temp = self.env, self.env.ins, self.map.tail.again()
src/hunyuan/stages.py:63:        env, nc, span = self.env, self.env.nc, self.map.qkv.again()
src/hunyuan/stages.py:85:        env, att, mixes, all_mix, span = self.env, self.att, self.mixes, self.all_mix, self.map.late_x.again()
src/hunyuan/stages.py:89:        self.late_rows = b_cq, b_co, row(env, "h_bdown", env.ins["hunyuan_b_down"], self.map.b_down.again())
src/hunyuan/stages.py:112:        temp = env.tile("h_gated", [OWN, D], F32, self.map.qkv.start)
src/hunyuan/stages.py:132:        span = self.map.cross.again()
src/hunyuan/stages.py:133:        env.stream.side(self.w_up0, self.map.qkv.start)
src/hunyuan/stages.py:163:        env, nc, span = self.env, self.env.nc, Span(self.map.qkv.start + 8448, 6144)
src/hunyuan/stages.py:164:        temp = self.map.mem.again()
src/hunyuan/stages.py:167:        self.x_more = env.tile("h_x_more", [MORE, D], F32, self.map.late_x.start + D * 6)
src/hunyuan/stages.py:182:        with self.part.opened(self.map.next.again()) as send:
src/hunyuan/stages.py:188:        env, part, span = self.env, self.part, self.map.next.again()
src/hunyuan/stages.py:193:        with self.more.opened(self.map.more.again(), "late") as send:
src/hunyuan/stages.py:199:        env.filler.add(self.feed_more(self.map.more_hid.again()))
src/hunyuan/stages.py:207:        yield from self.more.down(self.late_rows[2], CHUNKS, self.map.next.again(), span, (6, 7), (6, 7), "late")
src/hunyuan/plan.py:13:def up_loads(ins):
src/hunyuan/plan.py:14:    return [columns(f"h_wup{m}", ins["hunyuan_w_up"], 128 * m, 384, KD) for m in range(0, MH, 3)]
src/hunyuan/ffn.py:24:            w = env.stream.take(f"h_wup{m // 3 * 3}")
src/hunyuan/ffn.py:29:                env.stream.done(f"h_wup{m - 2}")
src/whisper/stages.py:26:        env, mem = self.env, self.map.mem.start
src/whisper/stages.py:31:        yield from cross_kv.run(env, self.b_cv, b_ck[:], self.k_t, self.v, (mem, mem + 2560, mem + 5120), self.map.frames_t, banks)
src/whisper/stages.py:34:        keep, span, temp = self.map.small3.again(), self.map.rows3.again(), self.map.temp3
src/common/stream.py:10:    return Load(name, [p, count, cols], [(lambda t: t[:], src)])
src/common/stream.py:17:    return Load(name, [128, chunks, at], parts)
src/common/stream.py:19:    return Load(name, [128, chunks, width], [(lambda t: t[:], w[:, first:first + width].rearrange("(k p) c -> p k c", p=128))])
~~~

How large is h_wup0, the side load at qkv.start, so that the bytes behind it are known?

~~~text
$ grep -rnE '.*' src/hunyuan/plan.py
1:from src.common.stream import columns, rows, side_by_side
2:from src.common.types import ALL
3:from src.hunyuan.config import D, E, KD, KM, MH
4:SPEC = {
5:    "hunyuan_w_mod": (None, ALL), "hunyuan_b_mod": (ALL,),
6:    **{f"hunyuan_w_{n}": (None, ALL) for n in ("q", "k", "v", "ck", "cv", "up")},
7:    **{f"hunyuan_b_{n}": (ALL,) for n in ("q", "k", "v", "ck", "cv", "up")},
8:    "hunyuan_w_down": (ALL, None),
9:}
10:def loads_before(ins):
11:    return [rows("h_wmod", ins["hunyuan_w_mod"], 0, KD),
12:            side_by_side("h_wckv", [ins["hunyuan_w_ck"], ins["hunyuan_w_cv"]], KM)]
13:def up_loads(ins):
14:    return [columns(f"h_wup{m}", ins["hunyuan_w_up"], 128 * m, 384, KD) for m in range(0, MH, 3)]
15:def loads(ins):
16:    out = [side_by_side("h_wqkv", [ins[f"hunyuan_w_{n}"] for n in "qkv"], KD)]
17:    out += [rows(f"h_wo{r}", ins["hunyuan_w_o"], 2 * E * r, 2, p=E) for r in range(8)]
18:    out += [rows(f"h_w{n}{k}", ins[f"hunyuan_w_{n}"], 128 * k, 1) for n in ("cq", "co") for k in range(KD)]
19:    out += up_loads(ins)[1:]
20:    out += [rows(f"h_wdn{m}", ins["hunyuan_w_down"], 128 * m, 2) for m in range(0, MH, 2)]
21:    assert KD * 128 == D
22:    return out
~~~

Every map.qkv use was printed: h_wup0 is 11*384*2 = 8448 bytes, h_next_t and h_more_t follow to 8448+288+1856 = 10592, and qkv ends at 14592. Its last 2560 bytes are free once project_mix has read h_all_mix. Does the build now pass w_mem_t, and does h_n3_xn over w_mem stop it?

The message names w_mem_t at 140800 = late_x.start (129536) plus 11264, held by h_bco. In attention h_x1 takes 5632 bytes, h_xb 2816, h_bcq 2816, so h_bco covers 11264 to 14080. The changed frames_t puts each odd w_mem_t on 11264 to 13824. The filler in cross_attention reaches turn(1, 0) ahead of cross.output, whose Dense reads h_bco on the manually ordered PE. The copy into w_mem_t waits for that read, turn_ps stays held, and w_ck_ps waits on the PE ahead of it. late_x has 16384-14080 = 2304 bytes left, too few, and h_x_more later covers 8448 to 14080. The last 2560 bytes of qkv, 12032 to 14592, lie behind h_more_t (end 10592); h_all_mix there is read in project_mix, before the filler's first step of whisper.before.

~~~diff
--- a/src/sbuf_map.py
+++ b/src/sbuf_map.py
@@ -31,7 +31,7 @@
         assert self.b_down.end <= self.tail.start
         self.audio = at(w, SMALL + HALL - 2560, "cross keys and values")
         self.audio_w = at(w + SMALL + HALL, 8192, "w_ck"), at(work.end - 8192, 8192, "w_cv")
-        self.frames_t = self.audio.end, self.late_x.start + 11264
+        self.frames_t = self.audio.end, self.qkv.end - 2560
         self.next = at(p0, 10752, "rows for the next layer")
         self.more = at(p0 + 10752, HALL, "the other rows, gathered")
         self.more_hid = at(self.audio.end, 2560 + 8192, "hidden of the other rows")
~~~

w_mem_t should no longer wait for h_bco. The build may still stop at h_n3_xn: fills sum to 5.1 in norm3 and end before turn(4, 1), whose w_mem at mem+2560 meets h_n3_xn up to mem+2880. If that order is harmless, the check likely passes.

~~~text
tile_stack_falcon_hunyuan_whisper.py: 46 modules, 1938 lines
E   concourse.bass_interp.DeadlockException: Deadlock detected!
E   Tile h_n3_v_5090 (needed by I-5093, InstTensorScalarPtr from src/common/norms.py:7) is waiting for a slot of tag 'offset=176448 bytes=32 bufs=1 align_bytes=32' of pool 'sbuf' (bufs=1); live tiles on the bytes of that tag's free slots: w_mem_4731.
E   Tile h_n3_h_5091 (needed by I-5095, InstTensorScalarPtr from src/common/norms.py:10) is waiting for a slot of tag 'offset=176480 bytes=32 bufs=1 align_bytes=32' of pool 'sbuf' (bufs=1); live tiles on the bytes of that tag's free slots: w_mem_4731.
E   Tile w_wo11_6042 (needed by I-6043, InstDMACopy from src/common/stream.py:44) is waiting for a slot of tag 'offset=13824 bytes=2560 bufs=1 align_bytes=32' of pool 'sbuf' (bufs=1); live tiles on the bytes of that tag's free slots: w_wqkv_5056.
E   If tiles on the same bytes must be live at the same time, give one of them other bytes, for example with offset= or a larger ring window.
Core 0 deadlocked waiting for tile slot h_n3_v_5090 (space=SB, bytes=4096, tag=Some("offset=176448 bytes=32 bufs=1 align_bytes=32_sbuf_95")) in I-5093
Core 0 deadlocked waiting for tile slot h_n3_h_5091 (space=SB, bytes=4096, tag=Some("offset=176480 bytes=32 bufs=1 align_bytes=32_sbuf_95")) in I-5095
Core 0 deadlocked waiting for tile slot w_wo11_6042 (space=SB, bytes=327680, tag=Some("offset=13824 bytes=2560 bufs=1 align_bytes=32_sbuf_95")) in I-6043
(cores stuck: [0]; every core's waits and its program are in check.log)
1 failed
~~~

The build passed w_mem_t and stopped at h_n3_v and h_n3_h, at mem+2880 and mem+2912, held by w_mem at mem+2560. The patch reorders the three frame slots so that only slot 0 lies under norm3's 2976 bytes. Does the kernel now build and pass in the simulator?

176448 is mem+2880: h_n3_mv and h_n3_inv (32 each), h_n3_xn (2816), then h_n3_v, h_n3_h and h_n3_a reach mem+2976. Slot 1 of the frames, mem+2560 to 5120, holds w_mem[4]. The changed yields give 5.5 a tile after a start of 0.8. The fills ahead of norm3 take 2.8+3.1+3.3+2.2+2.4+1.8+1.7 = 17.3, the end of tile 2; norm3's fill takes 2.0+0.9+0.9+0.4+0.9 = 5.1 and stops before turn(4, 1). The PE transposes of h_n3_xn thus stand ahead of turn(4, 1), which frees w_mem[4], while h_n3_v waits for that release. Three frames at mem, mem+2560 and mem+5120 with the later turns set it off. Slots 1 and 2 fit at mem+6656 and mem+4096 of the 9216 bytes; slot 0's w_mem[3] is turned before norm3.

~~~diff
--- a/src/whisper/stages.py
+++ b/src/whisper/stages.py
@@ -28,7 +28,7 @@
         b_ck = env.tile("w_bck", [128, 3], F32, self.keep)
         env.nc.vector.tensor_copy(b_ck[:, 0:2], two["b"])
         env.nc.vector.tensor_copy(b_ck[:, 2:3], one["b"])
-        yield from cross_kv.run(env, self.b_cv, b_ck[:], self.k_t, self.v, (mem, mem + 2560, mem + 5120), self.map.frames_t, banks)
+        yield from cross_kv.run(env, self.b_cv, b_ck[:], self.k_t, self.v, (mem, mem + 6656, mem + 4096), self.map.frames_t, banks)
     def run(self, x, y_at, quiet):
         env, ins, nc, cols = self.env, self.env.ins, self.env.nc, self.cols
         keep, span, temp = self.map.small3.again(), self.map.rows3.again(), self.map.temp3
~~~

The h_n3_v cycle should go, and the wait of w_wo11 for w_wqkv, likely a consequence, should go with it. The filler still ends before Whisper's swap (33.8 in total). The check likely passes; semaphore counts of the merged gather remain the open risk.

~~~text
tile_stack_falcon_hunyuan_whisper.py: 46 modules, 1938 lines
Relative error of output 0 in the simulator: 4.642e-03
Relative error of output 1 in the simulator: 5.012e-03
Relative error of output 2 in the simulator: 6.550e-03
1 passed
~~~

The fix was run again with one part left out at a time (lines of the changed kernel):
- src/hunyuan/cross_kv.py:10: needed; without it: E   TypeError: hunyuan_cross_kv__run() takes 8 positional arguments but 9 were given
- src/hunyuan/cross_kv.py:25: needed; without it: E   concourse.bass_interp.DeadlockException: Deadlock detected!
- src/hunyuan/stages.py:44: needed; without it: E   TypeError: hunyuan_cross_kv__run() missing 1 required positional argument: 'banks'
- src/sbuf_map.py:34: needed; without it: E   concourse.bass_interp.DeadlockException: Deadlock detected!
- src/whisper/stages.py:31: needed; without it: E   concourse.bass_interp.DeadlockException: Deadlock detected!

## Why

The change fails at the build, in Tile's scheduler, through three cycles. By 02-tile.md the first write to a tile placed by offset waits for the last use of tiles written before on its bytes. In src/hunyuan/cross_kv.py h_kn, kept until finish(), lay under f_h2t; frames_t[1] put w_mem_t over h_bco; the slot at mem+2560 held w_mem when norm3 needed h_n3_v. The first two patches each moved the stop to other tiles, and with the third the check passed; leaving out any one of the three placements brought a deadlock again, whose tiles are not printed.

In these three places, shared bytes deadlocked where the PE's last read of the old tile was issued behind PE work that depended on the new tile's first write, and the kernel passed where no such pair was left.

Read before the verdict: src/sbuf_map.py:1-70, src/schedule.py:1-75, src/hunyuan/stages.py:1-80, src/hunyuan/stages.py:80-159, src/common/arena.py:1-60, src/common/order.py:1-50, src/hunyuan/cross.py:1-66, docs/trainium-docs/programming-models/02-tile.md:46-66, src/whisper/cross_kv.py:1-62, src/hunyuan/stages.py:154-212.
